# Will this change to a Trainium2 kernel pass its check?

The kernel runs 3 model parts in a row (bertl, mixerl, mpt1b) on the 8 cores of one Trainium2 chip. It is written with Tile and Bass and kept as a source tree under src/, which a build step joins into one file. The check builds it, runs it in the instruction-level simulator with the race detector on, and compares the outputs with a reference. The source before the change passes.

## The change

~~~diff
--- a/src/bertl/ffn.py
+++ b/src/bertl/ffn.py
@@ -1,33 +1,37 @@
 from src.bertl.config import UNIT_TILES
 from src.common.arena import Banks
 from src.common.dims import BF16, KT, P
-from src.common.mlp import Shared
+from src.common.mlp import Joint, Shared
 from src.common.tokens import KEPT, REST
 def receive(k):
-    tiles = [k.arena.sb(f"other_{name}", [P, KT, n], BF16) for name, n in (("kept", KEPT), ("rest", REST))]
-    k.put(other_kept=tiles[0], other_rest=tiles[1])
+    tiles = [k.arena.sb("other_kept", [P, KT, KEPT], BF16), k.arena.sb("both_rest", [P, 2, KT, REST], BF16)]
+    k.put(other_kept=tiles[0], both_rest=tiles[1])
     return tiles
 class Ffn:
-    def __init__(self, k):
-        self.k, self.sets = k, {}
-        self.banks = Banks(k.arena, (2, 3, 4, 5, 6, 7))
+    def __init__(self, k, hT):
+        self.k, self.banks = k, Banks(k.arena, (2, 3, 4, 5, 6, 7))
         self.w_up = [k.stream.take(f"wup{u}.{a}") for u in range(2) for a in range(2)]
-    def share(self, name, hT):
-        k = self.k
-        self.sets[name] = Shared(k, name, hT, k.take(f"other_{name}"), UNIT_TILES)
-        self.sets[name].swap()
-    def up(self, name, which):
-        self.sets[name].up(which, self.w_up, "bup", self.banks)
-    def ups_done(self):
+        self.kept = Shared(k, "kept", hT, k.take("other_kept"), UNIT_TILES)
+        self.kept.swap()
+    def up_kept(self, which):
+        self.kept.up(which, self.w_up, "bup", self.banks)
+    def share_rest(self, rest):
+        self.rest = Joint(self.k, "rest", self.k.take("both_rest"), UNIT_TILES)
+        rest.to_features(self.rest.both[:, 0])
+        self.rest.swap()
+    def down_kept(self):
+        self.w_down = [self.k.stream.take(f"wdown{j}") for j in range(4)]
+        self.kept.down_other(self.w_down, self.banks)
+    def total_kept(self):
+        total = self.kept.down_own(self.w_down, self.banks, "bdown", (0, 1), self.kept.hT)
+        self.kept.add_back(total)
+        return total
+    def up_rest(self):
+        self.rest.up(self.w_up, "bup", self.banks)
         self.k.stream.free(4)
-    def take_down(self):
-        self.w_down = [self.k.stream.take(f"wdown{j}") for j in range(4)]
-    def down_other(self, name, banks=None):
-        self.sets[name].down_other(self.w_down, banks or self.banks)
-    def down_own(self, name, sum_banks, banks=None, act_only=False):
-        part = self.sets[name]
-        part.act_only = act_only
-        return part.down_own(self.w_down, banks or self.banks, "bdown", sum_banks, part.hT)
-    def add_back(self, name, total):
-        self.sets[name].add_back(total)
+    def down_rest_units(self):
+        return self.rest.down_units(self.w_down, "bdown", Banks(self.k.arena, (2, 3, 4, 5)), (6, 7))
+    def send_rest(self):
+        self.rest.send_back()
+        self.k.stream.free(4)
 
--- a/src/bertl/layer.py
+++ b/src/bertl/layer.py
@@ -17,19 +17,15 @@
     parts = proj.begin(k)
     k.consts.make_table(1, 3)
     k.rows.spread(("gm0", "bm0", "gt", "bt"), Banks(k.arena, (0, 1, 2, 3)))
-    k.warm.run(8, 0)
+    k.warm.run(3, 0)
     hT, rest = proj.run(k, attention, parts)
-    ffn = Ffn(k)
-    ffn.share("kept", hT)
-    ffn.up("kept", 0)
-    ffn.share("rest", rest.to_features())
-    ffn.up("kept", 1)
+    ffn = Ffn(k, hT)
+    ffn.up_kept(0)
+    ffn.share_rest(rest)
+    ffn.up_kept(1)
     mixerl_tokens.load(k)
     k.stream.issue(6)
-    ffn.take_down()
-    ffn.down_other("kept")
+    ffn.down_kept()
     mixerl_tokens.prepare(k)
-    total = ffn.down_own("kept", (0, 1))
-    ffn.add_back("kept", total)
-    return *rows(k, "kept", total), ffn
+    return *rows(k, "kept", ffn.total_kept()), ffn
 
--- a/src/bertl/plan.py
+++ b/src/bertl/plan.py
@@ -3,7 +3,6 @@
 from src.common.dims import D, KT
 from src.common.loads import deep_chunks, interleaved, wide_chunks
 from src.common.tokens import BLOCK, KEPT, REST
-SETS = (("kept", KEPT, "b.down"), ("rest", REST, "b.rest"))
 BUFS = [
     *(Buf(f"xs{t}", D * 2, "b.load", "b.load") for t in range(TT)),
     Buf("xT", KT * BLOCK * 2, "b.load", "b.attn"),
@@ -19,15 +18,18 @@
     Buf("x_rest", D * 2, "b.load", "b.proj"),
         Buf("n_kept", D * 2, "b.proj", "b.proj"),
     Buf("n_rest", D * 2, "b.proj", "b.up"),
-    *(Buf(f"hT_{n}", KT * t * 2, "b.proj", last) for n, t, last in SETS),
-    *(Buf(f"other_{n}", KT * t * 2, "b.attn", last) for n, t, last in SETS),
-    *(Buf(f"hid_{n}{i}", UNIT_TILES * t * 2, "b.proj", last) for n, t, last in SETS for i in range(2)),
-    *(Buf(f"back_{n}", KT * t * 2, "b.proj", last) for n, t, last in SETS),
-    *(Buf(f"{f}_{n}", KT * t * 2, "b.down", last) for n, t, last in SETS for f in ("forth", "zT")),
+    *(Buf(f"{n}_kept", KT * KEPT * 2, "b.proj", "b.down") for n in ("hT", "back")),
+    Buf("other_kept", KT * KEPT * 2, "b.attn", "b.down"),
+    *(Buf(f"hid_kept{i}", UNIT_TILES * KEPT * 2, "b.proj", "b.down") for i in range(2)),
+    *(Buf(f"{n}_kept", KT * KEPT * 2, "b.down", "b.down") for n in ("forth", "zT")),
+    Buf("both_rest", 2 * KT * REST * 2, "b.attn", "b.rest"),
+    Buf("hid_rest", 2 * UNIT_TILES * REST * 2, "b.up", "b.rest"),
+    Buf("back_rest", KT * REST * 2, "b.up", "m.up"),
+    *(Buf(f"{n}_rest", KT * REST * 2, "b.late", "m.up") for n in ("forth", "zT")),
     *(Buf(n, D * 2, "b.proj", "m.up") for n in ("gm0", "bm0")),
     Buf("packed_rows", 5 * D * 2, "b.load", "b.proj"),
     Buf("y_kept", D * 2, "b.out", "m.up"),
-    Buf("y_rest", D * 2, "m.join", "m.up"),
+    Buf("y_rest", D * 2, "m.up", "m.down"),
 ]
 def loads(k):
     ins = k.ins
--- a/src/bertl/proj.py
+++ b/src/bertl/proj.py
@@ -26,10 +26,8 @@
         self.n = self.k.arena.sb(f"n_{self.name}", [P, D], BF16)
         self.stats.normalize(self.n[: self.rows, HALVES[0]], self.ps[0][: self.rows])
         self.stats.normalize_act(self.n[: self.rows, HALVES[1]], self.ps[1][: self.rows])
-    def to_features(self):
-        hT = self.k.arena.sb(f"hT_{self.name}", [P, KT, self.rows], BF16)
-        to_features(self.k, hT, self.n, self.rows, self.places, "ga", "ba")
-        return hT
+    def to_features(self, out):
+        to_features(self.k, out, self.n, self.rows, self.places, "ga", "ba")
 def begin(k):
     parts = [Part(k, "kept", (4, 5), (0, 1)), Part(k, "rest", (6, 7), (2, 3))]
     for part in parts:
@@ -42,7 +40,8 @@
     kept.project(mix_kept, w)
     kept.normalize()
     rest.project(mix_rest, w)
-    hT = kept.to_features()
+    hT = k.arena.sb("hT_kept", [P, KT, KEPT], BF16)
+    kept.to_features(hT)
     rest.normalize()
     k.stream.free(2)
     return hT, rest
--- a/src/common/mlp.py
+++ b/src/common/mlp.py
@@ -25,7 +25,7 @@
         self.hid = [k.arena.sb(f"hid_{name}{i}", [P, units, self.tokens], BF16) for i in range(2)]
         self.back = k.arena.sb(f"back_{name}", [P, TILES, self.tokens], BF16)
     def swap(self):
-        self.arrival = self.k.pair.swap(self.other, self.hT, [self.back])
+        self.arrival = self.k.pair.swap((self.other, self.other[:]), (self.hT, self.hT[:]), [self.back])
     def up(self, which, chunks, bias, banks):
         if which:
             self.arrival.wait(self.k.nc.tensor)
@@ -39,7 +39,7 @@
             else:
                 k.nc.vector.tensor_copy(out=part[:, m, :], in_=ps)
         down(k, chunks, self.hid[1], banks, copy)
-        self.arrival = k.pair.swap(self.back, part)
+        self.arrival = k.pair.swap((self.back, self.back[:]), (part, part[:]))
     def down_own(self, chunks, banks, bias, sum_banks, residual=None):
         k = self.k
         out = k.arena.sb(f"zT_{self.name}", [P, TILES, self.tokens], BF16)
@@ -60,4 +60,46 @@
         self.arrival.wait(self.k.nc.tensor)
         for m in range(TILES):
             total.add(self.back, m, last=m % (TILES // 2) == TILES // 2 - 1)
+class Joint:
+    def __init__(self, k, name, both, units):
+        self.k, self.name, self.both = k, name, both
+        self.tokens = both.shape[3]
+        self.hid = k.arena.sb(f"hid_{name}", [P, units, 2, self.tokens], BF16)
+        self.back = k.arena.sb(f"back_{name}", [P, TILES, self.tokens], BF16)
+    def swap(self):
+        self.arrival = self.k.pair.swap((self.both, self.both[:, 1]), (self.both, self.both[:, 0]), [self.back])
+    def up(self, chunks, bias, banks):
+        k = self.k
+        self.arrival.wait(k.nc.tensor)
+        for m in range(self.hid.shape[1]):
+            w, cols = chunks[2 * (m // TILES) : 2 * (m // TILES) + 2], slice(m % TILES * P, (m % TILES + 1) * P)
+            ps = banks.tile([P, 2, self.tokens], F32, "up")
+            accumulate(k, ps[:], [(w[kt // ROWS][:, kt % ROWS, cols], self.both[:, :, kt, :]) for kt in range(2 * ROWS)])
+            k.nc.scalar.activation(out=self.hid[:, m], in_=ps[:], func=ACT.Gelu_apprx_tanh, bias=k.consts.column(bias, m))
+    def down_units(self, chunks, bias, banks, sum_banks):
+        k = self.k
+        self.part = k.arena.sb(f"forth_{self.name}", [P, TILES, self.tokens], BF16)
+        self.out = k.arena.sb(f"zT_{self.name}", [P, TILES, self.tokens], BF16)
+        self.total = TokenSum(k, self.tokens, sum_banks)
+        def unit(m):
+            cols, kts = slice(m * P, (m + 1) * P), range(self.hid.shape[1])
+            ps = banks.tile([P, 2, self.tokens], F32, "dn")
+            for kt in kts:
+                w = chunks[kt // ROWS][:, kt % ROWS, cols]
+                k.nc.tensor.matmul(ps[:], lhsT=w, rhs=self.hid[:, kt], start=kt == 0, stop=False)
+            k.nc.tensor.matmul(ps[:, 0], lhsT=k.consts.ident[:], rhs=self.both[:, 0, m, :], start=False, stop=True)
+            k.nc.scalar.activation(out=self.out[:, m, :], in_=ps[:, 0], func=ACT.Identity, bias=k.consts.column(bias, m))
+            k.nc.scalar.copy(out=self.part[:, m, :], in_=ps[:, 1])
+            if m >= LAG:
+                self.total.add(self.out, m - LAG)
+        return [lambda m=m: unit(m) for m in range(TILES)]
+    def send_back(self):
+        for m in range(TILES - LAG, TILES):
+            self.total.add(self.out, m)
+        self.arrival = self.k.pair.swap((self.back, self.back[:]), (self.part, self.part[:]))
+    def add_back(self):
+        self.arrival.wait(self.k.nc.tensor)
+        for m in range(TILES):
+            self.total.add(self.back, m, last=m % (TILES // 2) == TILES // 2 - 1)
+        return self.total
 
--- a/src/common/pair.py
+++ b/src/common/pair.py
@@ -7,9 +7,10 @@
     def swap(self, out, src, releases=()):
         sends = self.k.sends
         arrived = sends.arrival()
-        with sends.section(ENGINES, [src, out], releases) as pool:
+        tiles = [out[0]] if out[0] is src[0] else [src[0], out[0]]
+        with sends.section(ENGINES, tiles, releases) as pool:
             for arm in pool.switch_core_id(n=ARMS):
                 pid, routing_id, mask = route(arm, rank_of(arm) ^ 1, ENGINES)
-                pool.remote_dma(out[:], src[:], arrived, sends.sem, pid, routing_id, mask)
-        return Arrival(arrived, ENGINES, out)
+                pool.remote_dma(out[1], src[1], arrived, sends.sem, pid, routing_id, mask)
+        return Arrival(arrived, ENGINES, out[0])
 
--- a/src/schedule.py
+++ b/src/schedule.py
@@ -7,7 +7,7 @@
 from src.common.consts import Consts
 from src.common.dims import CHUNK_BYTES
 from src.common.exchange import Exchange
-from src.common.order import ENGINES
+from src.common.order import ENGINES, emit
 from src.common.pair import Pair
 from src.common.rows import Rows
 from src.common.stages import STAGES
@@ -56,29 +56,28 @@
     k.stream.add_late()
     k.stream.issue(3)
     arrival = mixerl_tokens.scatter(k, y)
-    ffn.up("rest", 0)
-    ffn.up("rest", 1)
-    ffn.ups_done()
-    ffn.down_other("rest")
+    ffn.up_rest()
+    units = ffn.down_rest_units()
+    emit(*units[:4])
     arrival = mixerl_tokens.mix(k, arrival)
-    total = ffn.down_own("rest", (6, 7), Banks(k.arena, (2, 3, 4, 5)), act_only=True)
-    ffn.add_back("rest", total)
-    k.warm.run(5, 1)
-    k.stream.free(4)
-    arrival.wait(k.nc.gpsimd)
-    kept_out.send(y, y[:KEPT, :])
+    emit(*units[4:])
+    ffn.send_rest()
+    k.warm.run(12, 1)
     def after_join(join):
         k.stream.issue(after=join)
-        y_rest, rest_out = bertl_rows(k, "rest", total, act=False)
+        kept_out.send(y, y[:KEPT, :])
+    def rest_rows():
+        y_rest, rest_out = bertl_rows(k, "rest", ffn.rest.add_back(), act=False)
         rest_out.send(y_rest, y_rest[:REST, :])
-        kept_out.store()
-        rest_out.store()
+        folded.fold(range(4))
+        outs.append(rest_out)
+    outs = [kept_out]
     folded = Folded(k)
-    fillers = [lambda: folded.fold(range(4)), lambda: folded.fold(range(4, 8))]
-    y1, stats, y1_out = mixerl.channel_mix(k, y, arrival, after_join, fillers)
+    y1, stats, y1_out = mixerl.channel_mix(k, y, arrival, after_join, [rest_rows, lambda: folded.fold(range(4, 8))])
     def after_gather(arrival):
-        arrival.wait(k.nc.gpsimd)
+        arrival.wait(k.nc.gpsimd, k.nc.sync)
         y1_out.send(y1, y1[:, :])
-        y1_out.store()
+        for rows in (*outs, y1_out):
+            rows.store()
     mpt1b.run(k, y1, stats, folded, after_gather)
 
~~~

## Review

The change moves the rest tokens to a Joint class, changes Pair.swap and defers kept_out.send. How does src/schedule.py order the calls before the change?

~~~text
$ cat -n src/schedule.py | sed -n '1,80p'
1	from src.bertl import layer as bertl
2	from src.bertl import load_x
3	from src.bertl import plan as bertl_plan
4	from src.bertl.out import rows as bertl_rows
5	from src.common.arena import Banks, Buf, open_arena
6	from src.common.arrival import Sends
7	from src.common.consts import Consts
8	from src.common.dims import CHUNK_BYTES
9	from src.common.exchange import Exchange
10	from src.common.order import ENGINES
11	from src.common.pair import Pair
12	from src.common.rows import Rows
13	from src.common.stages import STAGES
14	from src.common.state import Kernel
15	from src.common.stream import Stream
16	from src.common.tokens import KEPT, REST
17	from src.common.warm import Warm
18	from src.mixerl import layer as mixerl
19	from src.mixerl import plan as mixerl_plan
20	from src.mixerl import tokens as mixerl_tokens
21	from src.mpt1b import layer as mpt1b
22	from src.mpt1b.mlp import Folded
23	from src.mpt1b import plan as mpt1b_plan
24	SLOTS, LATE_SLOTS = 14, 4
25	LATE_FROM = "b.out"
26	ROWS = {"bo": "bertl_b_o", "gm0": "bertl_g_m", "bm0": "bertl_b_m", "gt": "mixerl_g_t0", "bt": "mixerl_b_t0"}
27	def common_bufs():
28	    first, last = STAGES[0], STAGES[-1]
29	    bufs = [Buf(f"ring{i}", CHUNK_BYTES, first, last) for i in range(SLOTS)]
30	    bufs += [Buf(f"ring{SLOTS + i}", CHUNK_BYTES, LATE_FROM, last) for i in range(LATE_SLOTS)]
31	    bufs += [Buf("ident", 256, first, last), Buf("ones", 256, first, last), Buf("zeros", 1024, first, last), Buf("opening", 64, first, last), Buf("col_rows", 512, first, "b.proj"), Buf("minus_half", 4, first, last)]
32	    bufs += [Buf("col_table0", 512, first, last), Buf("col_table1", 512, first, last)]
33	    return bufs
34	def run(tc, ins, outs):
35	    k = Kernel(tc, ins, outs)
36	    bufs = common_bufs() + bertl_plan.BUFS + mixerl_plan.BUFS + mpt1b_plan.BUFS
37	    with open_arena(tc, bufs, STAGES) as arena, tc.tile_pool(name="scratch", bufs=4) as scratch, tc.manual_schedule(engines=ENGINES):
38	        k.arena, k.scratch = arena, scratch
39	        k.sends, k.exchange, k.pair, k.warm = Sends(k), Exchange(k), Pair(k), Warm(k)
40	        k.stream = Stream(k, bertl_plan.loads(k) + mixerl_plan.loads(k) + mpt1b_plan.loads(k), SLOTS, LATE_SLOTS)
41	        loads(k)
42	        layers(k)
43	def loads(k):
44	    k.consts, k.rows = Consts(k), Rows(k, ROWS)
45	    k.consts.load_table(0, k.nc.scalar)
46	    pid = k.nc.sync.partition_id()
47	    load_x.load_block(k, pid)
48	    k.stream.issue(3)
49	    load_x.load_own(k, pid, *k.rows.pieces())
50	    k.stream.issue(2)
51	    k.consts.load_table(1, k.nc.sync)
52	    k.stream.issue(8)
53	    k.stream.hold()
54	def layers(k):
55	    y, kept_out, ffn = bertl.start(k)
56	    k.stream.add_late()
57	    k.stream.issue(3)
58	    arrival = mixerl_tokens.scatter(k, y)
59	    ffn.up("rest", 0)
60	    ffn.up("rest", 1)
61	    ffn.ups_done()
62	    ffn.down_other("rest")
63	    arrival = mixerl_tokens.mix(k, arrival)
64	    total = ffn.down_own("rest", (6, 7), Banks(k.arena, (2, 3, 4, 5)), act_only=True)
65	    ffn.add_back("rest", total)
66	    k.warm.run(5, 1)
67	    k.stream.free(4)
68	    arrival.wait(k.nc.gpsimd)
69	    kept_out.send(y, y[:KEPT, :])
70	    def after_join(join):
71	        k.stream.issue(after=join)
72	        y_rest, rest_out = bertl_rows(k, "rest", total, act=False)
73	        rest_out.send(y_rest, y_rest[:REST, :])
74	        kept_out.store()
75	        rest_out.store()
76	    folded = Folded(k)
77	    fillers = [lambda: folded.fold(range(4)), lambda: folded.fold(range(4, 8))]
78	    y1, stats, y1_out = mixerl.channel_mix(k, y, arrival, after_join, fillers)
79	    def after_gather(arrival):
80	        arrival.wait(k.nc.gpsimd)
~~~

schedule.py lines 55 to 79 show the old order, and line 5 imports Banks, Buf and open_arena from src/common/arena.py. How does the arena place a Buf, and how do Banks and PSUM tiles get their bank?

~~~text
$ cat -n src/common/arena.py | sed -n '1,59p'
1	from contextlib import contextmanager
2	from dataclasses import dataclass
3	import concourse.bass as bass
4	from src.common.dims import BANK, P
5	ALIGN = 64
6	SBUF_BYTES = 192 * 1024
7	@dataclass(frozen=True)
8	class Buf:
9	    name: str
10	    bytes: int
11	    first: str
12	    last: str
13	def pack(bufs, stages, limit=SBUF_BYTES):
14	    order = {s: i for i, s in enumerate(stages)}
15	    placed, offsets = [], {}
16	    for b in sorted(bufs, key=lambda b: (-(order[b.last] - order[b.first]), -b.bytes)):
17	        lo, hi = order[b.first], order[b.last]
18	        assert lo <= hi, b
19	        size = -(-b.bytes // ALIGN) * ALIGN
20	        taken = sorted((o, o + n) for o, n, f, l in placed if f <= hi and lo <= l)
21	        at = 0
22	        for start, end in taken:
23	            if at + size <= start:
24	                break
25	            at = max(at, end)
26	        assert at + size <= limit, f"SBUF plan is full: {b} at {at}; {report(placed, stages)}"
27	        assert b.name not in offsets, b.name
28	        placed.append((at, size, lo, hi))
29	        offsets[b.name] = at
30	    return offsets
31	def report(placed, stages):
32	    return {s: sum(n for _, n, f, l in placed if f <= i <= l) for i, s in enumerate(stages)}
33	class Arena:
34	    def __init__(self, sbuf, psum, bufs, stages):
35	        self.sbuf, self.psum = sbuf, psum
36	        self.sizes = {b.name: b.bytes for b in bufs}
37	        self.offsets = pack(bufs, stages)
38	        self.top = max(self.offsets[n] + self.sizes[n] for n in self.sizes)
39	    def sb(self, name, shape, dtype, part=0):
40	        size = 1
41	        for n in shape[1:]:
42	            size *= n
43	        size *= 4 if "32" in str(dtype) else 2
44	        assert part + size <= self.sizes[name], (name, part + size, self.sizes[name])
45	        return self.sbuf.tile(list(shape), dtype, offset=self.offsets[name] + part, name=name)
46	    def ps(self, bank, shape, dtype, name="ps"):
47	        return self.psum.tile(list(shape), dtype, offset=bank * BANK, name=f"{name}{bank}")
48	class Banks:
49	    def __init__(self, arena, banks, step=1):
50	        self.arena, self.banks, self.step, self.at = arena, banks, step, 0
51	    def tile(self, shape, dtype, name="ps"):
52	        bank = self.banks[self.at % len(self.banks)]
53	        self.at += 1
54	        return self.arena.ps(bank, shape, dtype, name)
55	@contextmanager
56	def open_arena(tc, bufs, stages):
57	    with tc.tile_pool(name="arena", bufs=1) as sbuf:
58	        with tc.tile_pool(name="banks", bufs=1, space=bass.MemoryType.PSUM) as psum:
59	            yield Arena(sbuf, psum, bufs, stages)
~~~

arena.py lines 45 to 47 hand both SBUF and PSUM tiles to pool.tile at fixed offsets. What do the existing Shared, TokenSum-using and LAG lines of src/common/mlp.py do with their tiles and waits?

~~~text
$ cat -n src/common/mlp.py | sed -n '1,62p'
1	from src.common.dims import ACT, BF16, F32, P
2	from src.common.linear import accumulate
3	from src.common.loads import ROWS
4	from src.common.transpose import TokenSum
5	TILES = 8
6	LAG = 2
7	def up(k, chunks, hT, hid, bias, banks):
8	    kts = range(2 * ROWS)
9	    for m in range(hid.shape[1]):
10	        w, cols = chunks[2 * (m // TILES) : 2 * (m // TILES) + 2], slice(m % TILES * P, (m % TILES + 1) * P)
11	        ps = banks.tile([P, hid.shape[2]], F32, "up")
12	        accumulate(k, ps[:], [(w[kt // ROWS][:, kt % ROWS, cols], hT[:, kt, :]) for kt in kts])
13	        k.nc.scalar.activation(out=hid[:, m, :], in_=ps[:], func=ACT.Gelu_apprx_tanh, bias=k.consts.column(bias, m))
14	def down(k, chunks, hid, banks, evacuate, residual=None):
15	    for m in range(TILES):
16	        cols = slice(m * P, (m + 1) * P)
17	        ps = banks.tile([P, hid.shape[2]], F32, "dn")
18	        pairs = [(k.consts.ident[:], residual[:, m, :])] if residual is not None else []
19	        accumulate(k, ps[:], pairs + [(chunks[kt // ROWS][:, kt % ROWS, cols], hid[:, kt, :]) for kt in range(hid.shape[1])])
20	        evacuate(m, ps[:])
21	class Shared:
22	    def __init__(self, k, name, hT, other, units, act_only=False):
23	        self.k, self.name, self.hT, self.other, self.act_only = k, name, hT, other, act_only
24	        self.tokens = hT.shape[2]
25	        self.hid = [k.arena.sb(f"hid_{name}{i}", [P, units, self.tokens], BF16) for i in range(2)]
26	        self.back = k.arena.sb(f"back_{name}", [P, TILES, self.tokens], BF16)
27	    def swap(self):
28	        self.arrival = self.k.pair.swap(self.other, self.hT, [self.back])
29	    def up(self, which, chunks, bias, banks):
30	        if which:
31	            self.arrival.wait(self.k.nc.tensor)
32	        up(self.k, chunks, (self.hT, self.other)[which], self.hid[which], bias, banks)
33	    def down_other(self, chunks, banks):
34	        k = self.k
35	        part = k.arena.sb(f"forth_{self.name}", [P, TILES, self.tokens], BF16)
36	        def copy(m, ps):
37	            if m % 2 or self.act_only:
38	                k.nc.scalar.copy(out=part[:, m, :], in_=ps)
39	            else:
40	                k.nc.vector.tensor_copy(out=part[:, m, :], in_=ps)
41	        down(k, chunks, self.hid[1], banks, copy)
42	        self.arrival = k.pair.swap(self.back, part)
43	    def down_own(self, chunks, banks, bias, sum_banks, residual=None):
44	        k = self.k
45	        out = k.arena.sb(f"zT_{self.name}", [P, TILES, self.tokens], BF16)
46	        total = TokenSum(k, self.tokens, sum_banks)
47	        def add_bias(m, ps):
48	            b = k.consts.column(bias, m)
49	            if m % 2 or self.act_only:
50	                k.nc.scalar.activation(out=out[:, m, :], in_=ps, func=ACT.Identity, bias=b)
51	            else:
52	                k.nc.vector.tensor_scalar_add(out[:, m, :], ps, b)
53	            if m >= LAG:
54	                total.add(out, m - LAG)
55	        down(k, chunks, self.hid[0], banks, add_bias, residual)
56	        for m in range(TILES - LAG, TILES):
57	            total.add(out, m)
58	        return total
59	    def add_back(self, total):
60	        self.arrival.wait(self.k.nc.tensor)
61	        for m in range(TILES):
62	            total.add(self.back, m, last=m % (TILES // 2) == TILES // 2 - 1)
~~~

schedule.py lines 58 and 63 show scatter and mix of mixerl_tokens around the first part of the rest FFN. Which banks, tiles, engines and waits does src/mixerl/tokens.py use, and do its banks meet 2 to 7 of the rest FFN?

~~~text
$ cat -n src/mixerl/tokens.py | sed -n '1,75p'
1	from src.common.arena import Banks
2	from src.common.dims import ACT, BF16, CHUNK, CORES, D, F32, P
3	from src.common.linear import accumulate
4	from src.common.norm import RowStats, gain_bias_rows
5	from src.common.stream import load as stream_load
6	from src.common.tokens import KEPT, KEPT_PIECES, rows_of_one
7	from src.mpt1b import norm as mpt1b_norm
8	EPS = 1e-6
9	HT = 4
10	def receive_channels(k):
11	    tile = k.arena.sb("h0A", [KEPT, CORES, P], BF16)
12	    k.put(h0A=tile)
13	    return tile
14	def receive_other(k):
15	    tile = k.arena.sb("h2_other", [P, D // P, KEPT], BF16)
16	    k.put(h2_other=tile)
17	    return tile
18	def load(k):
19	    raw, pid = k.arena.sb("wtd", [P, HT, 768], BF16), k.nc.sync.partition_id()
20	    bias = k.arena.sb("btd", [KEPT, 1], BF16)
21	    column = k.ins["mixerl_b_td0"][:].unsqueeze(1)
22	    pieces = [(bias[first : first + n, :], rows_of_one(column, n, base, pid)) for first, n, base in KEPT_PIECES]
23	    pieces.append((raw[:], k.ins["mixerl_w_td0"].rearrange("(k p) n -> p k n", p=P)))
24	    stream_load(k, k.tc.alloc_semaphore("wtd"), [raw, bias], pieces)
25	    k.put(wtd_raw=raw, btd=bias)
26	def prepare(k):
27	    nc, arena = k.nc, k.arena
28	    raw = k.take("wtd_raw")
29	    own = arena.sb("wtd_own", [P, HT, CORES, KEPT], BF16)
30	    for h in range(HT):
31	        for first, n, base in KEPT_PIECES:
32	            picked = raw[:, h, base : base + CORES * n].rearrange("p (s i) -> p s i", i=n)
33	            nc.gpsimd.tensor_copy(out=own[:, h, :, first : first + n], in_=picked)
34	    k.put(wtd=own)
35	def scatter(k, y):
36	    stats = RowStats(k, KEPT, 2)
37	    stats.add(y[:KEPT])
38	    stats.finish(EPS)
39	    h = k.arena.sb("h0", [KEPT, D], BF16)
40	    gain, bias = k.rows["gt"], k.rows["bt"]
41	    for half in range(2):
42	        cols = slice(half * CHUNK, (half + 1) * CHUNK)
43	        stats.normalize(h[:, cols], y[:KEPT, cols])
44	        gain_bias_rows(k, h[:, cols], h[:, cols], gain[:KEPT, cols], bias[:KEPT, cols])
45	    out, t_in = k.take("h0A"), k.arena.sb("t_in", [KEPT, CORES, P], BF16)
46	    src = (h, h[:].rearrange("p (s c) -> p s c", s=CORES))
47	    arrival = k.exchange.all_to_all((out, out[:]), src, "R p S c -> S p R c", [t_in])
48	    k.put(t_in=t_in)
49	    return arrival
50	def mix(k, arrival):
51	    nc, h = k.nc, arrival.tile
52	    arrival.wait(nc.tensor)
53	    w = k.stream.take("wtu")
54	    gT = k.arena.sb("gT", [P, HT, P], BF16)
55	    banks = Banks(k.arena, [2, 3, 4, 5])
56	    for m in range(HT):
57	        ps = banks.tile([P, P], F32, "tu")
58	        accumulate(k, ps[:], [(w[:, r, m * P : (m + 1) * P], h[:, r, :]) for r in range(CORES)])
59	        nc.scalar.activation(out=gT[:, m, :], in_=ps[:], func=ACT.Gelu_apprx_tanh, bias=k.consts.column("btu", m))
60	    k.stream.free()
61	    wtd = k.take("wtd")
62	    t_out = k.arena.sb("t_out", [KEPT, CORES, P], BF16)
63	    banks = Banks(k.arena, [6, 7])
64	    for half in range(2):
65	        ps = banks.tile([KEPT, 4, P], F32, "td")
66	        for i in range(4):
67	            s = 4 * half + i
68	            accumulate(k, ps[:, i, :], [(wtd[:, m, s, :], gT[:, m, :]) for m in range(HT)])
69	        if half:
70	            nc.scalar.copy(out=t_out[:, 4:, :], in_=ps[:])
71	        else:
72	            nc.vector.tensor_copy(out=t_out[:, :4, :], in_=ps[:])
73	    t_in = k.take("t_in")
74	    releases = [mpt1b_norm.receive_tokens(k), receive_other(k)]
75	    return k.exchange.all_to_all((t_in, t_in[:]), (t_out, t_out[:]), "R p S c -> S p R c", releases)
~~~

tokens.py line 63 puts the td tiles of mix in banks 6 and 7, while the changed down_rest_units builds its TokenSum on (6, 7) before mix and keeps adding after it. When does TokenSum in src/common/transpose.py create its tiles, and does it start accumulation per add?

~~~text
$ cat -n src/common/transpose.py | sed -n '1,28p'
1	from src.common.dims import ACT, ALU, BF16, CHUNK, F32, KT, P
2	def transpose_tiles(k, out, src, rows, tiles, interleaved=False):
3	    ident = k.consts.ident
4	    for i, t in enumerate(tiles):
5	        tile = src[:rows, t::KT] if interleaved else src[:rows, t * P : (t + 1) * P]
6	        k.nc.tensor.transpose(out[:, i, :rows], tile, ident[:rows, :rows])
7	def to_features(k, out, src, rows, banks, gain, bias):
8	    ps = [k.arena.ps(b, [P, KT // 2, rows], BF16, "tr") for b in banks]
9	    half = KT // 2
10	    for i in range(2):
11	        transpose_tiles(k, ps[i], src, rows, range(i * half, (i + 1) * half))
12	    for t in range(half):
13	        g, b = k.consts.column(gain, t), k.consts.column(bias, t)
14	        k.nc.vector.tensor_scalar(out=out[:, t, :], in0=ps[0][:, t, :], scalar1=g, scalar2=b, op0=ALU.mult, op1=ALU.add)
15	        g, b = k.consts.column(gain, half + t), k.consts.column(bias, half + t)
16	        k.nc.scalar.activation(out=out[:, half + t, :], in_=ps[1][:, t, :], func=ACT.Identity, scale=g, bias=b)
17	class TokenSum:
18	    def __init__(self, k, rows, banks):
19	        self.k, self.rows = k, rows
20	        self.ps = [k.arena.ps(b, [P, CHUNK], F32, "sum") for b in banks]
21	        self.fresh = [True, True]
22	    def add(self, src, m, last=False):
23	        half, at = divmod(m, KT // 2)
24	        first, self.fresh[half] = self.fresh[half], False
25	        out = self.ps[half][: self.rows, at * P : (at + 1) * P]
26	        self.k.nc.tensor.matmul(out, lhsT=src[:, m, : self.rows], rhs=self.k.consts.ident[:], start=first, stop=last, skip_group_check=True)
27	    def half(self, h):
28	        return self.ps[h][: self.rows]
~~~

schedule.py imports ENGINES from src/common/order.py, and the change adds emit from there. What does emit do with the four units it is given, and does it reorder instructions?

~~~text
$ cat -n src/common/order.py | sed -n '1,19p'
1	from concourse import mybir
2	ENGINES = {
3	    mybir.EngineType.PE,
4	    mybir.EngineType.Activation,
5	    mybir.EngineType.DVE,
6	    mybir.EngineType.Pool,
7	    mybir.EngineType.SP,
8	}
9	def emit(*units):
10	    for u in units:
11	        u()
12	def weave(main, filler, every=1, first=0):
13	    filler = list(filler)
14	    for i, unit in enumerate(main):
15	        unit()
16	        if i >= first and (i - first) % every == every - 1 and filler:
17	            filler.pop(0)()
18	    for unit in filler:
19	        unit()
~~~

order.py lines 9 to 11 show that emit calls the units in turn without reordering. tokens.py lines 63 to 65 and transpose.py line 20 put td and sum tiles on the same banks 6 and 7, the sums still used after mix, and arena.py lines 45 to 47 use tile with an offset in SBUF and PSUM. Which docs lines explain offsets, release of a tile by a later one, and a use after release?

~~~text
$ grep -rnE 'offset=|stale|after it is released|release|older tile|deadlock' docs
(library or docs, not printed)
~~~

The grep in docs pointed to docs/trainium-docs/programming-models/02-tile.md lines 48 to 65. What do these lines say happens when an older tile is used after an overlapping tile is written?

~~~text
$ cat -n docs/trainium-docs/programming-models/02-tile.md | sed -n '44,68p'
(library or docs, not printed)
~~~

02-tile.md line 48 says of tiles with offsets that a first write waits for the last use of tiles written earlier on the bytes; line 62 says that one instruction reading a tile and writing another that overlaps it ends the compile as a deadlock. schedule.py line 37 uses manual_schedule. What do the docs say of manual_schedule order and of the Deadlock detected message?

~~~text
$ grep -rnE 'manual_schedule|Deadlock detected' docs/trainium-docs/programming-models/02-tile.md
(library or docs, not printed)
~~~

02-tile.md lines 184 and 206 say that inside the region each listed engine keeps the written order, and that the compile ends when an instruction waits for a slot which only a later one of its own engine frees. tokens.py line 60 frees one chunk in mix and the changed send_rest frees four after it, as schedule.py line 67 did. How does src/common/stream.py pick the slot to free and issue?

~~~text
$ cat -n src/common/stream.py | sed -n '1,54p'
1	from collections import deque
2	from dataclasses import dataclass
3	from concourse import mybir
4	from src.common.dims import BF16
5	DMA_INC = 16
6	WAIT = mybir.DependencyInfo(mybir.DependencyClass.Sync, mybir.DependencyReason.DATA)
7	@dataclass(frozen=True)
8	class Load:
9	    name: str
10	    shape: tuple
11	    pieces: tuple
12	def load(k, sem, tiles, pieces, engine=None, after=None):
13	    engine = engine or k.nc.sync
14	    with k.tc.tile_critical(done={(sem, DMA_INC * len(pieces)): tiles}) as section:
15	        for out, source in pieces:
16	            engine.dma_start(out=out, in_=source).then_inc(sem, DMA_INC)
17	    if after is not None:
18	        k.tc.add_manual_dep(section, after.ins.name, WAIT)
19	class Stream:
20	    def __init__(self, k, loads, slots, late):
21	        self.k, self.loads = k, list(loads)
22	        self.sems = [k.tc.alloc_semaphore(f"slot{i}") for i in range(slots + late)]
23	        self.free_slots, self.late = deque(range(slots)), range(slots, slots + late)
24	        self.used, self.tiles = deque(), {}
25	        self.issued = self.taken = 0
26	        self.held, self.gate = False, None
27	    def issue(self, count=99, after=None):
28	        self.gate = after
29	        while count and self.free_slots and self.issued < len(self.loads):
30	            one, slot = self.loads[self.issued], self.free_slots.popleft()
31	            tile = self.k.arena.sb(f"ring{slot}", one.shape, BF16)
32	            load(self.k, self.sems[slot], [tile], [(tile[where], source) for where, source in one.pieces], after=self.gate)
33	            self.tiles[self.issued], self.gate = tile, None
34	            self.used.append(slot)
35	            self.issued += 1
36	            count -= 1
37	    def take(self, name):
38	        assert self.loads[self.taken].name == name, (self.loads[self.taken].name, name)
39	        tile = self.tiles[self.taken]
40	        self.taken += 1
41	        return tile
42	    def ahead(self, name):
43	        return next(self.tiles[i] for i in range(self.taken, self.issued) if self.loads[i].name == name)
44	    def free(self, count=1):
45	        for _ in range(count):
46	            self.free_slots.append(self.used.popleft())
47	        if not self.held:
48	            self.issue()
49	    def add_late(self):
50	        self.free_slots.extend(self.late)
51	        if not self.held:
52	            self.issue()
53	    def hold(self):
54	        self.held = True
~~~

tokens.py line 68 fills the td tiles through accumulate. Does src/common/linear.py issue these matmuls on nc.tensor with start on the first, the same engine that adds into the rest sum?

~~~text
$ cat -n src/common/linear.py | sed -n '1,11p'
1	from src.common.dims import P
2	def accumulate(k, out, pairs):
3	    pairs = list(pairs)
4	    for i, (lhsT, rhs) in enumerate(pairs):
5	        k.nc.tensor.matmul(out, lhsT=lhsT, rhs=rhs, start=i == 0, stop=i == len(pairs) - 1)
6	def feature_tiles(k, chunk, rhs, tiles, width, banks, evacuate, first=0):
7	    from_dtype = banks[1]
8	    for i in range(tiles):
9	        ps = banks[0].tile([P, width], from_dtype, "lin")
10	        accumulate(k, ps[:], [(chunk[:, kt, i * P : (i + 1) * P], rhs(kt)) for kt in range(chunk.shape[1])])
11	        evacuate(first + i, ps)
~~~

linear.py answered: td uses nc.tensor as the sums do. This points to deadlock: the build should refuse the cycle on bank 6. The first-fit placement of memory, the group stop in unit(), switch and queue order, and the late y store were not fully closed.

## Verdict

1. The change creates the rest TokenSum on banks 6 and 7 and runs units 0 to 3 before mixerl_tokens.mix; units 4 to 7, send_rest and add_back follow it. Before, schedule.py lines 63 to 64 built that sum after mix.
2. With LAG = 2 (mlp.py line 6), units 2 and 3 add tiles 0 and 1. transpose.py lines 20 to 26 put these in half 0, a [P, CHUNK] F32 tile in bank 6.
3. Mix, unchanged, puts td half 0 in bank 6 (tokens.py lines 63 to 68) through nc.tensor.matmul (linear.py line 5). Its first write must wait for the last use of the sum (02-tile.md line 48).
4. That use lies later: unit 4 adds tile 2 to the same half, and add_back adds more. These matmuls stand behind td on PE, and manual_schedule keeps PE order (order.py line 3, schedule.py line 37). So td waits for matmuls behind it: 02-tile.md line 206 names this a deadlock. Bank 7 is harmless: its first sum write is in unit 6, after td.
5. Slots: stream.py frees in FIFO order with unchanged counts 4, 1, 4; closed.
6. Open: first-fit placement, the PSUM group stop in unit(), and the swap within both_rest. They weigh less than step 4.

Forecast: deadlock.

## The check

~~~text
tile_stack_bertl_mixerl_mpt1b.py: 42 modules, 1439 lines
E   concourse.bass_interp.DeadlockException: Deadlock detected!
E   Tile td6_5130 (needed by I-5131, InstMatmult from src/common/linear.py:5) is waiting for a slot of tag 'offset=12288 bytes=2048 bufs=1 align_bytes=32' of pool 'banks' (bufs=1); all of that tag's slots are held by sum6_5001.
E   If the tiles on a line above must be live at the same time, raise bufs= for their tag or give some of them another tag.
E   If tiles on the same bytes must be live at the same time, give one of them other bytes, for example with offset= or a larger ring window.
Core 0 deadlocked waiting for tile slot td6_5130 (space=PSUM, bytes=262144, tag=Some("offset=12288 bytes=2048 bufs=1 align_bytes=32_banks_98")) in I-5131
(cores stuck: [0]; every core's waits and its program are in check.log)
1 failed
~~~

## Finding the cause

The run showed the build refusing td6, whose bank sum6 holds: the forecast deadlock. One cure is to give td banks that hold no live tile while mix runs; 0 and 1 hold the kept sum, read by rows before mix. What does warm.run put on its bank?

~~~text
$ cat -n src/common/warm.py | sed -n '1,10p'
1	from src.common.dims import BF16, CHUNK, F32, P
2	class Warm:
3	    def __init__(self, k):
4	        self.k = k
5	        self.zeros = k.arena.sb("zeros", [P, CHUNK], BF16)
6	        k.nc.gpsimd.memset(self.zeros[:], 0.0)
7	    def run(self, count, bank):
8	        ps = self.k.arena.ps(bank, [P, CHUNK], F32, "warm")
9	        for _ in range(count):
10	            self.k.nc.tensor.matmul(ps[:], lhsT=self.zeros[:, :P], rhs=self.zeros[:], start=True, stop=True)
~~~

The changed src now holds Joint and the rest sum. Which lines name banks 0 or 1, or call warm, the sums and emit, between bertl.start and join?

~~~text
$ grep -rnE '\(0, 1\)|\[6, 7\]|\(6, 7\)|warm\.run|emit\(|mixerl_tokens\.|ffn\.' src
src/mpt1b/layer.py:9:    k.warm.run(12, 3)
src/bertl/proj.py:32:    parts = [Part(k, "kept", (4, 5), (0, 1)), Part(k, "rest", (6, 7), (2, 3))]
src/bertl/layer.py:20:    k.warm.run(3, 0)
src/bertl/layer.py:23:    ffn.up_kept(0)
src/bertl/layer.py:24:    ffn.share_rest(rest)
src/bertl/layer.py:25:    ffn.up_kept(1)
src/bertl/layer.py:26:    mixerl_tokens.load(k)
src/bertl/layer.py:28:    ffn.down_kept()
src/bertl/layer.py:29:    mixerl_tokens.prepare(k)
src/bertl/layer.py:30:    return *rows(k, "kept", ffn.total_kept()), ffn
src/bertl/attention.py:14:        self.single, self.heads = Banks(k.arena, [6, 7]), {}
src/bertl/attention.py:38:        weave([lambda t=t: first.tile(t) for t in range(TT)], fillers + self._values(0, 1))
src/bertl/attention.py:41:        emit(*self._values(2), lambda: first.place(0, 0), lambda: first.place(1, 1), *self._values(3, 4))
src/bertl/attention.py:48:        emit(*units[:2])
src/bertl/attention.py:54:        emit(*units[:2])
src/bertl/attention.py:58:        emit(*self.heads[3].units())
src/bertl/attention.py:61:        releases = [mixerl_tokens.receive_channels(k), *ffn.receive(k)]
src/bertl/ffn.py:26:        total = self.kept.down_own(self.w_down, self.banks, "bdown", (0, 1), self.kept.hT)
src/bertl/ffn.py:33:        return self.rest.down_units(self.w_down, "bdown", Banks(self.k.arena, (2, 3, 4, 5)), (6, 7))
src/bertl/scores.py:8:    extra = slice(0, 1) if odd else slice(HD, HD + 1)
src/bertl/scores.py:18:            for odd in (0, 1):
src/bertl/scores.py:22:        for odd in (0, 1):
src/schedule.py:58:    arrival = mixerl_tokens.scatter(k, y)
src/schedule.py:59:    ffn.up_rest()
src/schedule.py:60:    units = ffn.down_rest_units()
src/schedule.py:61:    emit(*units[:4])
src/schedule.py:62:    arrival = mixerl_tokens.mix(k, arrival)
src/schedule.py:63:    emit(*units[4:])
src/schedule.py:64:    ffn.send_rest()
src/schedule.py:65:    k.warm.run(12, 1)
src/schedule.py:70:        y_rest, rest_out = bertl_rows(k, "rest", ffn.rest.add_back(), act=False)
src/common/order.py:9:def emit(*units):
src/mixerl/tokens.py:63:    banks = Banks(k.arena, [6, 7])
src/mixerl/channels.py:23:    to_features(k, hT, n, KEPT, (0, 1), "gc", "bc")
src/mixerl/channels.py:38:    total = shared.down_own(w, banks, "cdown", (0, 1))
src/mixerl/channels.py:40:    k.warm.run(9, 2)
~~~

The printed check names td6 as the tile that waits for a slot and sum6 as the tile that holds it. Which lines of check.log name stuck tiles, slots or waits?

~~~text
$ grep -rnE 'waiting for|held by|sum6|td6|stuck' check.log
4:Core 0, ins I-5132, InstMatmult from src/common/linear.py:5 deadlocked waiting for instruction I-5131, InstMatmult from src/common/linear.py:5 to start in instruction I-5132
5:Core 0, ins I-5133, InstMatmult from src/common/linear.py:5 deadlocked waiting for instruction I-5132, InstMatmult from src/common/linear.py:5 to start in instruction I-5133
6:Core 0, ins I-5134, InstMatmult from src/common/linear.py:5 deadlocked waiting for instruction I-5133, InstMatmult from src/common/linear.py:5 to start in instruction I-5134
7:Core 0, ins I-5135, InstMatmult from src/common/linear.py:5 deadlocked waiting for instruction I-5134, InstMatmult from src/common/linear.py:5 to start in instruction I-5135
8:Core 0, ins I-5136, InstMatmult from src/common/linear.py:5 deadlocked waiting for instruction I-5134, InstMatmult from src/common/linear.py:5 to start in instruction I-5136
9:Core 0, ins I-5136, InstMatmult from src/common/linear.py:5 deadlocked waiting for instruction I-5135, InstMatmult from src/common/linear.py:5 to start in instruction I-5136
10:Core 0, ins I-5137, InstMatmult from src/common/linear.py:5 deadlocked waiting for instruction I-5134, InstMatmult from src/common/linear.py:5 to start in instruction I-5137
11:Core 0, ins I-5137, InstMatmult from src/common/linear.py:5 deadlocked waiting for instruction I-5136, InstMatmult from src/common/linear.py:5 to start in instruction I-5137
12:Core 0, ins I-5138, InstMatmult from src/common/linear.py:5 deadlocked waiting for instruction I-5134, InstMatmult from src/common/linear.py:5 to start in instruction I-5138
13:Core 0, ins I-5138, InstMatmult from src/common/linear.py:5 deadlocked waiting for instruction I-5137, InstMatmult from src/common/linear.py:5 to start in instruction I-5138
14:Core 0, ins I-5139, InstMatmult from src/common/linear.py:5 deadlocked waiting for instruction I-5134, InstMatmult from src/common/linear.py:5 to start in instruction I-5139
15:Core 0, ins I-5139, InstMatmult from src/common/linear.py:5 deadlocked waiting for instruction I-5138, InstMatmult from src/common/linear.py:5 to start in instruction I-5139
16:Core 0, ins I-5140, InstMatmult from src/common/linear.py:5 deadlocked waiting for instruction I-5134, InstMatmult from src/common/linear.py:5 to start in instruction I-5140
17:Core 0, ins I-5140, InstMatmult from src/common/linear.py:5 deadlocked waiting for instruction I-5138, InstMatmult from src/common/linear.py:5 to start in instruction I-5140
18:Core 0, ins I-5140, InstMatmult from src/common/linear.py:5 deadlocked waiting for instruction I-5139, InstMatmult from src/common/linear.py:5 to start in instruction I-5140
19:Core 0, ins I-5141, InstMatmult from src/common/linear.py:5 deadlocked waiting for instruction I-5134, InstMatmult from src/common/linear.py:5 to start in instruction I-5141
[cut]
~~~

warm.py lines 8 to 10 answered: warm fills a whole bank with zero matmuls, and the printed check.log lines 4 to 19 show matmuls of linear.py line 5 waiting, directly or through one another, for I-5131 to start. This moves td to banks 0 and 1, whose kept sum bertl/layer.py line 30 finishes reading first in written order. Does the kernel then build and pass?

The message names td6, needed by matmul I-5131, waiting for the slot at offset 12288, which is 6 times 2048, held by sum6. Lines 60 and 61 of schedule.py create the rest TokenSum on banks 6 and 7 (ffn.py line 33) and run units 0 to 3; units 2 and 3 write bank 6. Line 62 then runs mix, whose td tiles use banks 6 and 7 (tokens.py line 63). The td write waits for the last use of sum6, but units 4 and 5 at line 63 and add_back at line 70 still add to sum6, behind td on PE, whose written order is kept, and bertl_rows takes the sum after them. The change that splits the units round mix set it off; before, the sum was created after mix.

~~~diff
--- a/src/mixerl/tokens.py
+++ b/src/mixerl/tokens.py
@@ -60,7 +60,7 @@
     k.stream.free()
     wtd = k.take("wtd")
     t_out = k.arena.sb("t_out", [KEPT, CORES, P], BF16)
-    banks = Banks(k.arena, [6, 7])
+    banks = Banks(k.arena, [0, 1])
     for half in range(2):
         ps = banks.tile([KEPT, 4, P], F32, "td")
         for i in range(4):
~~~

The build likely orders all tiles, since the kept sum in banks 0 and 1 is read before mix and the warm tile on bank 1 and the join transposes come after the td copies. The check then likely passes; the unstopped half group in Joint is the remaining doubt.

~~~text
tile_stack_bertl_mixerl_mpt1b.py: 42 modules, 1439 lines
Relative error of output 0 in the simulator: 4.709e-03
Relative error of output 1 in the simulator: 5.954e-03
Relative error of output 2 in the simulator: 6.782e-03
1 passed
~~~

## Why

The changed src/schedule.py runs units 0 to 3 of the rest down projection before mixerl_tokens.mix and units 4 to 7 after it. Units 2 and 3 add to sum6 in bank 6; units 4 and 5 and add_back add to it later. In src/mixerl/tokens.py, mix placed td6 in that bank, its matmuls written ahead of unit 4's on PE, an engine in the ENGINES of manual_schedule. The build stopped with td6 waiting for the slot held by sum6, whose remaining additions stood behind it; moving td to banks 0 and 1 passed. That patch moved both td tiles, so the runs do not isolate bank 7.

In these runs, td failed in a bank whose sum had additions before and after mix; it held where that sum's additions all followed mix, or where td lay in other banks.

Read before the verdict: src/schedule.py:1-80, src/common/arena.py:1-59, src/common/mlp.py:1-62, src/mixerl/tokens.py:1-75, src/common/transpose.py:1-28, src/common/order.py:1-19, docs/trainium-docs/programming-models/02-tile.md:44-68, src/common/stream.py:1-54, src/common/linear.py:1-11.
